# Will this change to a Trainium2 kernel pass its check?

The kernel runs 3 model parts in a row (gemma1b, dsv2, olmo1) on the 8 cores of one Trainium2 chip. It is written with Tile and Bass and kept as a source tree under src/, which a build step joins into one file. The check builds it, runs it in the instruction-level simulator with the race detector on, and compares the outputs with a reference. The source before the change passes.

## The change

~~~diff
--- a/src/common/kit.py
+++ b/src/common/kit.py
@@ -7,6 +7,7 @@
 from src.common.stream import Stream
 BF = mybir.dt.bfloat16
 F32 = mybir.dt.float32
+I32 = mybir.dt.int32
 ALU = mybir.AluOpType
 ACT = mybir.ActivationFunctionType
 X = mybir.AxisListType.X
--- a/src/common/stream.py
+++ b/src/common/stream.py
@@ -1,6 +1,8 @@
 from src.common.lanes import Mark
 def tiles(dram, k0, k1, p=128):
     return dram[p * k0 : p * k1, :].rearrange("(k p) c -> p k c", p=p)
+def columns(total, each):
+    return [slice(c, min(c + each, total)) for c in range(0, total, each)]
 class Stream:
     def __init__(self, k, depth=16):
         self.k, self.depth, self.count = k, depth, 0
--- a/src/dsv2/inputs.py
+++ b/src/dsv2/inputs.py
@@ -1,8 +1,8 @@
 import concourse.bass as bass
 from src.common.consts import Batch
 from src.common.kit import BF
-from src.common.stream import tiles
-from src.dsv2.config import FF, HIDDEN, PAD
+from src.common.stream import columns, tiles
+from src.dsv2.config import D, FF, HIDDEN, PAD
 def load_small(k):
     batch = Batch(k, k.pool, "dsv2_small")
     for name in ("cos", "sin"):
@@ -15,17 +15,18 @@
 def load_tiles(k, name, k0, k1, after=()):
     out = {"w_q": "d_wq_raw", "w_lift": "d_lift", "w_o": "d_wo"}[name]
     k.m.setdefault(("loaded", out), []).append(k.stream.load(k.sb[out][:, k0:k1, :], tiles(k.ins[f"dsv2_{name}"], k0, k1), after))
-def load_up(k, name, k0, k1, after):
-    out = k.sb[f"d_{name}"][:, FF * k0 : FF * k1].rearrange("p (k c) -> p k c", c=FF)
-    k.m.setdefault(f"d_{name}", []).append(k.stream.load(out, tiles(k.ins[f"dsv2_w_{name}"], k0, k1), after))
+def load_up(k, name, c, after):
+    out, c = k.sb[f"d_{name}"][:, 0 : FF * 16].rearrange("p (k c) -> p k c", c=FF), columns(FF, FF // 2)[c]
+    for k0 in (0, 8):
+        src = tiles(k.ins[f"dsv2_w_{name}"], k0, k0 + 8)[:, :, c]
+        k.m.setdefault(f"d_{name}", []).append(k.stream.load(out[:, k0 : k0 + 8, c], src, after))
 def pad(k, after):
     k.pool.wait(after)
     for name in ("d_gate", "d_up"):
         k.m["d_pad"] = k.pool.done(k.nc.gpsimd.memset(k.sb[name][:, 16 * FF : 16 * FF + PAD], 0.0))
-def load_down(k, k0, k1, after):
-    down, n, full = k.ins["dsv2_w_down"], HIDDEN[-1][1], min(k1, 5)
-    if k0 < full:
-        k.m.setdefault("d_down", []).append(k.stream.load(k.sb["d_down"][:, k0:full, :], tiles(down, k0, full), after))
-    if k1 == 6:
-        k.m.setdefault("d_down", []).append(k.stream.load(k.sb["d_down"][0:n, 5, :], down[640:684, :], after))
+def load_down(k, after):
+    down, n = k.ins["dsv2_w_down"], HIDDEN[-1][1]
+    for c in columns(D, 256):
+        k.m.setdefault("d_down", []).append(k.stream.load(k.sb["d_down"][:, 0:5, c], tiles(down, 0, 5)[:, :, c], after))
+    k.m["d_down"].append(k.stream.load(k.sb["d_down"][0:n, 5, :], down[640:684, :], after))
 
--- a/src/dsv2/lift.py
+++ b/src/dsv2/lift.py
@@ -2,7 +2,7 @@
 from src.common.norms import column_sums
 from src.common.ops import activate, mm, rsqrt, tt
 def _latents(k, g, j):
-    return k.sb[f"kvT{g}"][:, 0, 128 * j : 128 * j + 128]
+    return k.sb[f"kvT{g}"][:, 128 * j : 128 * j + 128]
 def latent_squares(k, g):
     k.m["lat_sq", g] = []
     for j in range(4):
--- a/src/dsv2/mlp.py
+++ b/src/dsv2/mlp.py
@@ -5,7 +5,7 @@
     (_, n), (h, c0), h0 = GROUPS[g], half(g), HIDDEN[j][0]
     k.pe.wait(k.m["d_pad"], k.m[w], k.m["xg", h], k.banks.free[bank])
     for kt in range(16):
-        t = mm(k, k.banks.acc(bank, 128, n), k.sb[w][:, FF * kt + h0 : FF * kt + h0 + 128], k.sb[f"xg{h}"][:, kt // 2, kt % 2, c0 : c0 + n],
+        t = mm(k, k.banks.acc(bank, 128, n), k.sb[w][:, FF * kt + h0 : FF * kt + h0 + 128], k.sb[f"xg{h}"][:, kt // 2, 128 * (kt % 2) + c0 : 128 * (kt % 2) + c0 + n],
                kt == 0, kt == 15, mark=kt == 15)
     return t
 def up_tile(k, g, j, banks):
@@ -36,16 +36,17 @@
     lane.wait(t)
     out = src[:, 4 * quad : 4 * quad + 4, i, :]
     e = k.banks.free[bank] = act_copy(k, out, y) if on_act else copy(k.dve, out, y)
-    if quad == 0:
-        k.m["d_y first", g] = e
-    else:
-        k.m["d_y", g, i] = k.exchange.scatter(sb[f"d_y_dst{g}"][:, :, i, :], src[:, :, i, :], "R p S t -> S p R t", after=[k.m["d_y first", g], e])
-def finish(k, g, i, bank):
+    k.m["d_y part", g, i, quad] = e
+    if i and quad:
+        parts = [k.m["d_y part", g, a, b] for a in (0, 1) for b in (0, 1)]
+        k.m["d_y", g] = k.exchange.scatter(sb[f"d_y_dst{g}"][:], src[:], "R p S i t -> S p R i t", after=parts)
+def finish(k, g, bank):
     sb, (c0, n) = k.sb, GROUPS[g]
-    y = k.banks.acc(bank, 128, n)
-    k.pe.wait(k.m["d_y", g, i], k.banks.free[bank])
+    y = k.banks.acc(bank, 128, 2 * n)
+    k.pe.wait(k.m["d_y", g], k.banks.free[bank])
     for r in range(8):
-        t = mm(k, y, k.c["ident"], sb[f"d_y_dst{g}"][:, r, i, :], r == 0, r == 7, mark=r == 7)
+        t = mm(k, y, k.c["ident"], sb[f"d_y_dst{g}"][:, r, :, :], r == 0, r == 7, mark=r == 7)
     k.dve.wait(t)
-    k.m["y1b", g, i] = k.banks.free[bank] = tt(k.dve, sb["y1b"][:, i, c0 : c0 + n], y, sb["x2"][:, i, c0 : c0 + n], ALU.add)
+    cols, y = slice(c0, c0 + n), y.rearrange("p (i t) -> p i t", i=2)
+    k.m["y1b", g] = k.banks.free[bank] = tt(k.dve, sb["y1b"][:, :, cols], y, sb["x2"][:, :, cols], ALU.add)
 
--- a/src/dsv2/out.py
+++ b/src/dsv2/out.py
@@ -1,5 +1,5 @@
 import concourse.bass as bass
-from src.common.kit import ALU, F32, X
+from src.common.kit import ALU, F32, I32, X
 from src.common.norms import over_tokens, squares
 from src.common.ops import copy, mm, rsqrt, tt
 from src.dsv2.config import YT
@@ -17,28 +17,28 @@
     shape = lambda a: a.rearrange("p (r o t) -> p r o t", r=8, o=1)
     dve.wait(k.m["d_out", g], k.m["gains"])
     for m in (0, 1):
-        x = sb[f"yT{g}"][:, :, bass.ds((k.dve_pid * 2 + m) % YT, 1), :]
+        x = sb[f"yr{g}"][:, :, bass.ds((k.dve_pid * 2 + m) % YT, 1), :]
         a = tt(dve, shape(sb["x2"][:, m, _cols(g)]), shape(k.banks.acc(bank, 128, 128, 128 * m)), x, ALU.add)
     k.banks.free[bank] = k.m["x2", g] = a
     dve.wait(a)
-    e = tt(dve, sb["xg_src"][:, g, :, :], sb["x2"][:, :, _cols(g)], over_tokens(k.g["d_m"], 128), ALU.mult)
-    before = [k.m["y0b", 2], k.m["y0_rows", 2].read if g else None]
-    k.m["xg", g] = k.exchange.gather(sb[f"xg{g}"][:], sb["xg_src"][:, g, :, :], "R p m t -> S p R m t", after=[e, *before])
+    e = tt(dve, sb["xg_src"][:, g, 0:256].rearrange("p (m t) -> p m t", m=2), sb["x2"][:, :, _cols(g)], over_tokens(k.g["d_m"], 128), ALU.mult)
+    k.m["xg_src", g] = e
     k.m["x2_sq", g] = squares(k, sb["x2"][:, :, _cols(g)], a, sb["x2_sq"][:, :, _cols(g)])
-def send_sums(k, g, bank):
-    sb, src = k.sb, k.sb.tiny(f"part_src{g}", [128, 1], F32)
-    sb.tiny(f"part{g}", [128, 8, 1], F32)
+def send(k, g, bank):
+    sb = k.sb
     k.pe.wait(k.m["x2_sq", g], k.m["ones"], k.banks.free[bank])
     for m in (0, 1):
         t = mm(k, k.banks.acc(bank, 128, 1), sb["x2_sq"][:, m, _cols(g)], sb["ones"][:, 0:1], m == 0, m == 1, mark=m == 1)
     k.dve.wait(t)
-    a = k.banks.free[bank] = copy(k.dve, src[:], k.banks.acc(bank, 128, 1))
-    k.m["part", g] = k.exchange.gather(sb[f"part{g}"][:], src[:], "R p c -> S p R c", after=[a])
+    a = k.banks.free[bank] = copy(k.dve, sb["xg_src"].bitcast(F32)[:, g, 128:129], k.banks.acc(bank, 128, 1))
+    before = [k.m["y0b", 2], k.m["y0_rows", 2].read if g else None]
+    k.m["xg", g] = k.exchange.gather(sb[f"xg{g}"].bitcast(I32)[:], sb["xg_src"].bitcast(I32)[:, g, :], "R p c -> S p R c", after=[a, k.m["xg_src", g], *before])
 def token_scales(k, g, bank):
     sb = k.sb
     total, scale = sb.tiny(f"x2_total{g}", [128, 1], F32), sb.tiny(f"x2_scale{g}", [128, 1], F32)
-    k.dve.wait(k.m["part", g])
-    a = k.dve.done(k.nc.vector.tensor_reduce(out=total[:], in_=sb[f"part{g}"][:].rearrange("p r c -> p c r"), axis=X, op=ALU.add))
+    k.dve.wait(k.m["xg", g])
+    parts = sb[f"xg{g}"].bitcast(F32)[:, :, 128:129].rearrange("p r c -> p c r")
+    a = k.dve.done(k.nc.vector.tensor_reduce(out=total[:], in_=parts, axis=X, op=ALU.add))
     k.act.wait(a, k.m["eps"])
     a = rsqrt(k, scale[:], scale[:], total[:], 1.0 / 2048, sb["eps"][:])
     k.pe.wait(a, k.m["ident_f"], k.banks.free[bank])
--- a/src/dsv2/plan.py
+++ b/src/dsv2/plan.py
@@ -6,8 +6,9 @@
         ("d_down", [128, 6, 2048], BF))
     row("C", 27264, ("d_wq_raw", [128, 16, 384], BF), ("d_wkv_raw", [128, 16, 192], BF))
     row("A", 0, ("d_gate", [128, 16 * FF + PAD], BF), ("d_up", [128, 16 * FF + PAD], BF))
-    at = row("D", 43712, *((f"yT{h}", [128, 8, 9, 16], BF) for h in (0, 1)), *((f"r{h}", [128, 8, 16], F32) for h in (0, 1)),
-             *((f"kvT{h}", [128, 2, 512], BF) for h in (0, 1)), *((f"kv_src{h}", [128, 2, 64], BF) for h in (0, 1)))
+    at = row("D", 43712, *((f"yr{h}", [128, 8, 11, 16], BF) for h in (0, 1)),
+             *((f"kvT{h}", [128, 512], BF) for h in (0, 1)), *((f"kv_src{h}", [128, 64], BF) for h in (0, 1)),
+             *((f"k_raw{h}", [128, 128], BF) for h in (0, 1)))
     row("D", at, ("qn", [128, 2, 256], BF), ("q_raw", [128, 256], BF), ("q_rot", [128, 256], BF), ("d_t1", [128, 128], F32),
         ("d_t2", [128, 128], F32), ("d_cosT", [128, 256], BF), ("d_sinT", [128, 256], BF), ("d_mix_src", [128, 2, 128], BF),
         ("k_rot", [128, 256], BF), ("kn", [128, 2, 256], BF), ("x2", [128, 2, 256], F32))
@@ -16,8 +17,8 @@
         ("d_probT0", [128, 2, 128], BF), ("d_v", [128, 2, 256], BF), ("d_mix0", [128, 8, 2, 128], BF))
     row("D", 8704, ("lat_sq1", [128, 4, 128], BF), ("lat_r1", [128, 128], F32), ("d_probn1", [128, 2, 256], BF), ("d_probT1", [128, 2, 256], BF))
     row("D", 13312, ("d_mix1", [128, 8, 2, 128], BF))
-    row("D", 17408, ("xg1", [128, 8, 2, 128], BF), ("d_prob1", [128, 2, 256], F32))
-    row("D", 27136, ("xg0", [128, 8, 2, 128], BF), ("xg_src", [128, 2, 2, 128], BF))
+    row("D", 17408, ("xg1", [128, 8, 258], BF), ("d_prob1", [128, 2, 256], F32))
+    row("D", 27136, ("xg0", [128, 8, 258], BF), ("xg_src", [128, 2, 258], BF))
     row("D", 12288, ("x2_sq", [128, 2, 256], BF))
     row("D", 0, ("r2", [128, 256], F32), ("d_a", [128, 6, 128], BF))
     row("D", 3584, ("y1_tok", [128, 2, 256], BF), *((f"d_hid{g}", [128, 6, n], BF) for g, (_, n) in enumerate(GROUPS)), ("y1b", [128, 2, 256], BF))
--- a/src/dsv2/project.py
+++ b/src/dsv2/project.py
@@ -1,33 +1,36 @@
 import concourse.bass as bass
-from src.common.kit import ALU
+from src.common.kit import ALU, F32
 from src.common.ops import mm, tt
 from src.dsv2.config import YT
+def y_of(k, g):
+    return k.sb[f"yr{g}"][:, :, 0:9, :]
+def r_of(k, g):
+    return k.sb[f"yr{g}"].bitcast(F32)[:].rearrange("p r a b -> p r (a b)")[:, :, 72:88]
 def latents(k, g, bank):
-    sb, out, y = k.sb, k.banks.acc(bank, 128, 128), k.sb[f"yT{g}"]
-    k.pe.wait(k.m["yT", g], k.m["d_wkv"], k.banks.free[bank])
-    for part in (0, 1):
-        for kt in range(YT):
-            w = sb["d_wkv"][:, kt, 64 * part : 64 * part + 128]
-            t = mm(k, out[:, 64 * part : 64 * part + 64], w, y[:, bass.ds(k.pe_parity * 4, 4), kt, :], kt == 0, kt == YT - 1, mark=kt == YT - 1)
-    parity = k.dve_pid % 2
-    k.dve.wait(t, k.m["r", g])
-    for part in (0, 1):
-        r, shape = sb[f"r{g}"][:, bass.ds(parity * 4, 4), :], lambda a: a.rearrange("p (a b) -> p a b", a=4)
-        e = tt(k.dve, shape(sb[f"kv_src{g}"][:, part, :]), shape(out[:, 64 * part : 64 * part + 64]), r, ALU.mult)
-    k.banks.free[bank] = e
-    out = sb[f"kvT{g}"][:].rearrange("p f (r t) -> p f r t", r=8)
-    k.m["kvT", g] = k.exchange.gather(out, sb[f"kv_src{g}"][:], "R p f t -> S p f R t", after=[e])
+    sb, out, y = k.sb, k.banks.acc(bank, 128, 192), y_of(k, g)
+    k.pe.wait(k.m["yr", g], k.m["d_wkv"], k.banks.free[bank])
+    for kt in range(YT):
+        mm(k, out[:, 0:64], sb["d_wkv"][:, kt, 0:128], y[:, bass.ds(k.pe_parity * 4, 4), kt, :], kt == 0, kt == YT - 1)
+    for kt in range(YT):
+        t = mm(k, out[:, 64:192], sb["d_wkv"][:, kt, 64:192], y[:, :, kt, :], kt == 0, kt == YT - 1, mark=kt == YT - 1)
+    k.dve.wait(t, k.m["yr", g])
+    quarter = lambda a: a.rearrange("p (a b) -> p a b", a=4)
+    e = tt(k.dve, quarter(sb[f"kv_src{g}"][:]), quarter(out[:, 0:64]), r_of(k, g)[:, bass.ds(k.dve_pid % 2 * 4, 4), :], ALU.mult)
+    k.m["kvT", g] = k.exchange.gather(sb[f"kvT{g}"][:].rearrange("p (r t) -> p r t", r=8), sb[f"kv_src{g}"][:], "R p t -> S p R t", after=[e])
+    every = lambda a: a.rearrange("p (a b) -> p a b", a=8)
+    k.m["k_raw", g] = k.banks.free[bank] = tt(k.dve, every(sb[f"k_raw{g}"][64:128, :]), every(out[64:128, 64:192]), r_of(k, g)[64:128], ALU.mult)
 def _cols(g):
     return slice(128 * g, 128 * g + 128)
 def query_tile(k, g, part, bank):
     sb = k.sb
-    k.pe.wait(k.m["yT", g], k.m["d_wq"], k.banks.free[bank])
+    k.pe.wait(k.m["yr", g], k.m["d_wq"], k.banks.free[bank])
     for kt in range(YT):
-        t = mm(k, k.banks.acc(bank, 128, 128), sb["d_wq"][:, kt, 128 * part : 128 * part + 128], sb[f"yT{g}"][:, :, kt, :],
+        t = mm(k, k.banks.acc(bank, 128, 128), sb["d_wq"][:, kt, 128 * part : 128 * part + 128], y_of(k, g)[:, :, kt, :],
                kt == 0, kt == YT - 1, mark=kt == YT - 1)
-    k.dve.wait(t, k.m["r", g])
+    k.dve.wait(t, k.m["yr", g])
     out = sb["q_raw"][:, _cols(g)] if part == 2 else sb["qn"][:, part, _cols(g)]
-    e = tt(k.dve, out, k.banks.acc(bank, 128, 128), sb[f"r{g}"][:].rearrange("p a b -> p (a b)"), ALU.mult)
+    by_core = lambda a: a.rearrange("p (a b) -> p a b", a=8)
+    e = tt(k.dve, by_core(out), by_core(k.banks.acc(bank, 128, 128)), r_of(k, g), ALU.mult)
     k.m["query", g, part] = k.banks.free[bank] = e
 def _rotate(k, out, raw, ready, bank, g, swap, twice=None):
     sb, dve, acc = k.sb, k.dve, k.banks.acc(bank, 128, 256)
@@ -46,6 +49,6 @@
     k.m["q_rot", g] = _rotate(k, k.sb["q_rot"][:, _cols(g)], k.sb["q_raw"][:, _cols(g)], k.m["query", g, 2], bank, g, k.c["swap64"])
 def rotate_keys(k, g, bank):
     rows = slice(64, 128)
-    raw = k.sb[f"kvT{g}"][rows, 1, 0:128]
-    k.m["k_rot", g] = _rotate(k, k.sb["k_rot"][:, _cols(g)], raw, k.m["kvT", g], bank, g, k.c["swap_twice"][rows, :], k.c["twice"][rows, :])
+    raw = k.sb[f"k_raw{g}"][rows, :]
+    k.m["k_rot", g] = _rotate(k, k.sb["k_rot"][:, _cols(g)], raw, k.m["k_raw", g], bank, g, k.c["swap_twice"][rows, :], k.c["twice"][rows, :])
 
--- a/src/dsv2/rows.py
+++ b/src/dsv2/rows.py
@@ -1,7 +1,7 @@
 from src.common.ops import copy, turn
 def rows(k, tile, bank):
     sb, cols = k.sb, slice(128 * tile, 128 * tile + 128)
-    k.pe.wait([k.m["y1b", g, m] for g in ((0, 1), (2,))[tile] for m in (0, 1)], k.banks.free[bank])
+    k.pe.wait([k.m["y1b", g] for g in ((0, 1), (2,))[tile]], k.banks.free[bank])
     for m in (0, 1):
         t = turn(k, k.banks.turn(bank, 128, 128, 128 * m), sb["y1b"][:, m, cols], k.c["ident"], mark=True)
     k.dve.wait(t)
--- a/src/gemma1b/finish.py
+++ b/src/gemma1b/finish.py
@@ -1,4 +1,4 @@
-from src.common.kit import ALU, F32
+from src.common.kit import ALU, F32, I32
 from src.common.norms import squares, token_scale
 from src.common.ops import act_copy, tt, turn
 from src.gemma1b.config import EACH, KT
@@ -7,27 +7,30 @@
 def start(k, g, bank):
     y, ready = total(k, g, bank)
     k.banks.free[bank] = norm_start(k, g, y, ready, k.g["g_m2"])
+def y0_of(k, g):
+    return k.sb[f"yr_src{g}"][:, 0:9, :]
 def end(k, g, bank):
-    sb, y = k.sb, k.sb[f"y0b{g}"][:]
+    sb, y = k.sb, y0_of(k, g)
     a = norm_end(k, g, bank)
     k.dve.wait(a)
     k.m["y0b", g] = k.m["norm free", g % 2] = tt(k.dve, y, sb[f"yg{g % 2}"][:], sb["x1"][:, :, own(g)], ALU.add)
     if g < 2:
-        k.m["yT", g] = k.exchange.gather(sb[f"yT{g}"][:], y, "R p k t -> S p R k t", after=[k.m["y0b", g]])
         k.m["y0 sq", g] = squares(k, y, k.m["y0b", g], sb[f"nsq{g % 2}"][:])
-def send_scale(k, g, bank):
-    sb, name = k.sb, f"r_src{g}"
+def send(k, g, bank):
+    sb, src = k.sb, k.sb[f"yr_src{g}"]
     ones = [sb["twos"][:] if kt < 7 else sb["ones"][:] for kt in range(KT)]
     ready = [k.m["y0 sq", g], k.m["twos"]]
-    a = k.m["norm free", g % 2] = token_scale(k, sb[f"nsq{g % 2}"][:], ready, sb.tiny(name, [128, EACH], F32)[:], 2048, bank, ones)
-    k.m["r", g] = k.exchange.gather(sb[f"r{g}"][:], sb[name][:], "R p t -> S p R t", after=[a])
+    scale = src.bitcast(F32)[:].rearrange("p a b -> p (a b)")[:, 72:88]
+    a = k.m["norm free", g % 2] = token_scale(k, sb[f"nsq{g % 2}"][:], ready, scale, 2048, bank, ones)
+    k.m["yr", g] = k.exchange.gather(sb[f"yr{g}"].bitcast(I32)[:].rearrange("p r a b -> p r (a b)"), src.bitcast(I32)[:].rearrange("p a b -> p (a b)"),
+                                      "R p f -> S p R f", after=[a, k.m["y0b", g]])
 def rows(k, g, banks):
     sb, done, before = k.sb, [], k.m.get("y0 read")
     k.pe.wait(k.m["y0b", g])
     for b, k0, k1 in ((banks[0], 0, 5), (banks[1], 5, 9)):
         k.pe.wait(k.banks.free[b])
         for kt in range(k0, k1):
-            t = turn(k, k.banks.turn(b, EACH, 128, 128 * (kt - k0)), sb[f"y0b{g}"][:, kt, :], k.c["ident"], mark=kt == k1 - 1)
+            t = turn(k, k.banks.turn(b, EACH, 128, 128 * (kt - k0)), y0_of(k, g)[:, kt, :], k.c["ident"], mark=kt == k1 - 1)
         k.act.wait(t, before)
         e = k.banks.free[b] = act_copy(k, sb["y0_tok"][:, 128 * k0 : 128 * k1], k.banks.turn(b, EACH, 128 * (k1 - k0)))
         done.append(e)
--- a/src/gemma1b/inputs.py
+++ b/src/gemma1b/inputs.py
@@ -1,7 +1,7 @@
 import numpy as np
 import concourse.bass as bass
 from src.common.consts import NEVER, Batch, inline
-from src.common.stream import tiles
+from src.common.stream import columns, tiles
 from src.gemma1b.config import FF, GROUPS, HIDDEN, KT, PAD, WINDOW
 def masks():
     out = []
@@ -24,10 +24,10 @@
     out = k.sb[name][:, FF * k0 : FF * k1].rearrange("p (k c) -> p k c", c=FF)
     k.m.setdefault(name, []).append(k.stream.load(out, tiles(k.ins[f"gemma1b_{name}"], k0, k1), after))
 def load_down(k, k0, k1, after=()):
-    down, n = k.ins["gemma1b_w_down"], HIDDEN[-1][1]
-    full = min(k1, 6)
-    if k0 < full:
-        k.m.setdefault("w_down", []).append(k.stream.load(k.sb["w_down"][:, k0:full, :], tiles(down, k0, full), after))
+    down, n, full = k.ins["gemma1b_w_down"], HIDDEN[-1][1], min(k1, 6)
+    for c in columns(1152, 288):
+        if k0 < full:
+            k.m.setdefault("w_down", []).append(k.stream.load(k.sb["w_down"][:, k0:full, c], tiles(down, k0, full)[:, :, c], after))
     if k1 == 7:
         k.m.setdefault("w_down", []).append(k.stream.load(k.sb["w_down"][0:n, 6, :], down[768:864, :], after))
 def pad(k):
--- a/src/gemma1b/plan.py
+++ b/src/gemma1b/plan.py
@@ -18,7 +18,7 @@
     for slot in (0, 1):
         at = row("D", at, (f"nsq{slot}", [128, KT, EACH], BF), (f"yg{slot}", [128, KT, EACH], F32), (f"x1g{slot}", [128, KT, EACH], F32))
     for g in range(GROUPS):
-        at = row("D", at, (f"h_src{g}", [128, KT, EACH], BF), (f"y0b{g}", [128, KT, EACH], BF))
+        at = row("D", at, (f"h_src{g}", [128, KT, EACH], BF), (f"yr_src{g}", [128, KT + 2, EACH], BF))
     at = row("D", at, ("y0_tok", [16, 1152], BF))
     assert at <= 43712
     for g in range(GROUPS):
--- a/src/olmo1/project.py
+++ b/src/olmo1/project.py
@@ -10,7 +10,7 @@
     k.m["o_rot"] = stt(dve, sb.tiny("o_rot", [128, 128], BF)[:], k.c["swap128"], k.g["sin"], temp[:], ALU.mult, ALU.add)
     k.m["ones_f"] = k.pool.done(k.nc.gpsimd.memset(sb.tiny("ones_f", [128, 1], F32)[:], 1.0))
 def send(k):
-    k.m["y1T"] = k.exchange.gather(k.sb["y1T"][:], k.sb["y1b"][:, :, 0:48], "R p m t -> S p R m t", after=[k.m["y1b", 0, 0], k.m["y1b", 0, 1]])
+    k.m["y1T"] = k.exchange.gather(k.sb["y1T"][:], k.sb["y1b"][:, :, 0:48], "R p m t -> S p R m t", after=[k.m["y1b", 0]])
 def center(k, bank):
     sb, y = k.sb, k.sb["y1T"][:].rearrange("p r m t -> p (r m) t")
     mean, t = column_sums(k, bank, [y[:, j, :] for j in range(16)], sb["over2048"][:], [k.m["y1T"], k.m["over2048"]])
--- a/src/schedule.py
+++ b/src/schedule.py
@@ -68,29 +68,29 @@
     attend.scores(k, 1, 3)
     qkv.values(k, 2)
     turn_x.own_x(k, 6)
+    inputs.load_down(k, 0, 2, k.pe.last)
     attend.turn_probs(k, 0, 4)
     attend.turn_probs(k, 1, 5)
     attend.mix(k, 7)
 def gemma1b_out(k):
     consts.turn_gains(k, 6)
     fold.turn_tables(k, 7)
-    inputs.load_down(k, 0, 3, k.m["mix"])
+    d_inputs.load_kv(k, [k.m["mix"], k.m["kr", "q", 1], k.m["xo"]])
+    for k0 in (0, 8):
+        d_inputs.load_tiles(k, "w_q", k0, k0 + 8)
     out.w_o(k, 0)
     for g in range(3):
         out.residual(k, g, (1, 6, 7)[g], 0)
     act_tables.use(k, "gelu")
 def stream_for_dsv2(k):
     done = [k.m["x1", 2], k.m["y_attn"]]
-    inputs.load_down(k, 3, 7, k.m["hT", 0])
-    d_inputs.load_kv(k, [k.m["kr", "q", 1], k.m["xo"]])
-    for k0 in (0, 8):
-        d_inputs.load_tiles(k, "w_q", k0, k0 + 8)
+    inputs.load_down(k, 2, 7, k.m["hT", 0])
     d_inputs.load_tiles(k, "w_lift", 0, 4)
     d_inputs.load_tiles(k, "w_o", 0, 16)
     d_inputs.pad(k, done)
-    for name in ("gate", "up"):
-        for k0 in (0, 4, 8, 12):
-            d_inputs.load_up(k, name, k0, k0 + 4, done)
+    for half in (0, 1):
+        for name in ("gate", "up"):
+            d_inputs.load_up(k, name, half, done)
 UP = ((0, 2), (1, 3))
 def gemma1b_down(k, g, banks=(0, 1, 2)):
     for c in range(3):
@@ -99,28 +99,25 @@
     up = lambda g, j: mlp.up_tile(k, g, j, UP[j % 2])
     for j in range(7):
         up(0, j)
+        for i in {1: (0, 1), 2: (2, 3), 3: (4, 5), 4: (6, 7), 5: (8,)}.get(j, ()):
+            fold.fold_tile(k, "wkv", i)
+    fold.fold_tile(k, "wq", 0)
     gemma1b_down(k, 0, (4, 5, 6))
-    for i in range(5):
-        fold.fold_tile(k, "wkv", i)
-    up(1, 0), up(1, 1)
-    for i in range(5, 9):
-        fold.fold_tile(k, "wkv", i)
-    up(1, 2)
-    act_tables.use(k, "exp")
+    for j in range(3):
+        up(1, j)
+        fold.fold_tile(k, "wq", 2 * j + 1), fold.fold_tile(k, "wq", 2 * j + 2)
+    act_tables.use(k, "exp")
+    up(1, 3)
     finish.start(k, 0, 7)
-    up(1, 3)
+    up(1, 4)
     finish.end(k, 0, 4)
-    up(1, 4)
-    finish.send_scale(k, 0, 5)
+    up(1, 5)
+    finish.send(k, 0, 5)
     act_tables.use(k, "gelu")
-    fold.fold_tile(k, "wq", 0), fold.fold_tile(k, "wq", 1)
-    up(1, 5)
-    fold.fold_tile(k, "wq", 2), fold.fold_tile(k, "wq", 3)
     up(1, 6)
+    fold.fold_tile(k, "wq", 7), fold.fold_tile(k, "wq", 8)
     act_tables.use(k, "exp")
     gemma1b_down(k, 1)
-    for i in range(4, 9):
-        fold.fold_tile(k, "wq", i)
     fold.fold_lift(k)
 def queries(k, g, banks):
     for part, bank in zip((2, 0, 1), banks):
@@ -130,6 +127,7 @@
     late = lambda j: mlp.late_tile(k, 2, j, UP[j % 2])
     project.latents(k, 0, 4)
     queries(k, 0, (5, 6, 7))
+    project.rotate_keys(k, 0, 4)
     late(0)
     finish.start(k, 1, 4)
     lift.latent_squares(k, 0)
@@ -138,8 +136,7 @@
     lift.keys(k, 0, 0, 6)
     lift.keys(k, 0, 1, 7)
     lift.latent_scales(k, 0, 4)
-    finish.send_scale(k, 1, 5)
-    project.rotate_keys(k, 0, 4)
+    finish.send(k, 1, 5)
     lift.values(k, 0, 5)
     lift.scale_keys(k, 0, 0, 6)
     lift.scale_keys(k, 0, 1, 7)
@@ -154,6 +151,7 @@
     late(5)
     project.latents(k, 1, 4)
     queries(k, 1, (5, 6, 7))
+    project.rotate_keys(k, 1, 4)
     late(6)
     act_tables.use(k, "gelu")
     mlp.late_act(k, 2)
@@ -163,7 +161,6 @@
     lift.keys(k, 1, 0, 6)
     lift.keys(k, 1, 1, 7)
     lift.latent_scales(k, 1, 4)
-    project.rotate_keys(k, 1, 3)
     lift.values(k, 1, 5)
     lift.scale_keys(k, 1, 0, 6)
     lift.scale_keys(k, 1, 1, 7)
@@ -176,15 +173,14 @@
     finish.end(k, 2, 3)
     d_out.residual(k, 0, 4)
     d_attend.turn_probs(k, 1, 0, 5)
+    d_out.send(k, 0, 0)
     d_attend.turn_probs(k, 1, 1, 4)
-    d_out.send_sums(k, 0, 0)
     d_attend.mix(k, 1, 0, 6)
     d_attend.mix(k, 1, 1, 7)
     finish.rows(k, 2, (2, 3))
     o_project.prepare(k)
 def stream_for_olmo1(k):
-    for k0 in (0, 2, 4):
-        d_inputs.load_down(k, k0, k0 + 2, k.m["folded"])
+    d_inputs.load_down(k, k.m["folded"])
     k.m["kT free"] = k.m["up done", 2]
     for c in (0, 1):
         o_inputs.load_keys(k, c, [k.m["query", 1, 1], k.m["down", 2]])
@@ -206,7 +202,7 @@
     d_out.w_o(k, 1, 4)
     d_out.residual(k, 1, 4)
     up(0, 3), up(0, 4)
-    d_out.send_sums(k, 1, 5)
+    d_out.send(k, 1, 5)
     up(0, 5)
     act_tables.use(k, "silu")
     d_mlp.act(k, 0)
@@ -216,8 +212,7 @@
     up(1, 1)
     turn_keys(k, (4, 5), 2, 3)
     up(1, 2)
-    for i in (0, 1):
-        d_mlp.finish(k, 0, i, 6 + i)
+    d_mlp.finish(k, 0, 6)
     o_project.send(k)
     up(1, 3)
     turn_keys(k, (4, 5), 4, 5)
@@ -246,8 +241,7 @@
     o_attend.turn_scores(k, 4, 5, 6)
     up(2, 3)
     o_attend.softmax(k, 5, 6)
-    for i in (0, 1):
-        d_mlp.finish(k, 1, i, 7)
+    d_mlp.finish(k, 1, 7)
     rows.rows(k, 0, 7)
     up(2, 4)
     o_attend.turn_probs(k, 5, 6)
@@ -261,8 +255,7 @@
     down(2, 1, 2, 3)
     for name, arrival in (("y0_rows0", k.m["y0_rows", 0]), ("y0_rows1", k.m["y0_rows", 1]), ("y0_rows2", k.m["y0_rows", 2]), ("y1_all0", k.m["y1_rows", 0])):
         k.finished.output(k.sp, name, arrival)
-    for i in (0, 1):
-        d_mlp.finish(k, 2, i, 6 + i)
+    d_mlp.finish(k, 2, 6)
     rows.rows(k, 1, 5)
 def run(k):
     gemma1b_attention(k)
~~~

## Review

The change merges several gathers, moves SBUF rows in src/dsv2/plan.py and src/gemma1b/plan.py, and reorders src/schedule.py. Which files does the source tree hold, so that the memory placement and stream code can be opened?

~~~text
$ wc -l src/*
    1 src/NAME
  206 src/build.py
    3 src/common/act_tables.py
   35 src/common/arena.py
   10 src/common/banks.py
   71 src/common/consts.py
   28 src/common/exchange.py
   17 src/common/finished.py
   33 src/common/kit.py
   29 src/common/lanes.py
   23 src/common/norms.py
   28 src/common/ops.py
   21 src/common/softmax.py
   16 src/common/stream.py
    7 src/common/warm.py
   28 src/dsv2/attend.py
    8 src/dsv2/config.py
   42 src/dsv2/fold.py
   30 src/dsv2/inputs.py
   37 src/dsv2/lift.py
   50 src/dsv2/mlp.py
   47 src/dsv2/out.py
   26 src/dsv2/plan.py
   50 src/dsv2/project.py
    9 src/dsv2/rows.py
   35 src/gemma1b/attend.py
    9 src/gemma1b/config.py
   35 src/gemma1b/finish.py
   49 src/gemma1b/inputs.py
   61 src/gemma1b/mlp.py
   43 src/gemma1b/out.py
   28 src/gemma1b/plan.py
   57 src/gemma1b/qkv.py
   18 src/gemma1b/tables.py
   45 src/gemma1b/turn_x.py
   32 src/main.py
   57 src/olmo1/attend.py
    3 src/olmo1/config.py
   14 src/olmo1/inputs.py
   14 src/olmo1/keys.py
   19 src/olmo1/out.py
   15 src/olmo1/plan.py
   46 src/olmo1/project.py
  278 src/schedule.py
 1713 total
~~~

The listing showed 44 source files, among them src/common/arena.py and the plan files. The change replaces the tiles yT, r, y0b and part with yr, yr_src and wider xg rows. What does src/common/arena.py do with a row, and what does it check or order between rows that share bytes?

~~~text
$ cat -n src/common/arena.py | sed -n '1,35p'
1	from concourse import mybir
2	BASE = 16512
3	ZONES = {"CONST": (0, 8192), "A": (8192, 46080), "B": (54272, 49152), "C": (103424, 47232), "D": (150656, 62176)}
4	SIZE = {mybir.dt.bfloat16: 2, mybir.dt.float32: 4}
5	class Arena:
6	    def __init__(self, nc):
7	        self.nc, self.tensors, self.tiny_at = nc, {}, ZONES["CONST"][0]
8	        self.used = set()
9	        nc.alloc_sbuf_tensor("arena", [128, sum(size for _, size in ZONES.values()) // 2], mybir.dt.bfloat16)
10	    def put(self, name, shape, dtype, zone, at):
11	        size = SIZE[dtype]
12	        for n in shape[1:]:
13	            size *= n
14	        start, room = ZONES[zone]
15	        assert at % 32 == 0 and at + size <= room, (name, zone, at, size, room)
16	        self.tensors[name] = self.nc.alloc_sbuf_tensor_at(name, list(shape), dtype, offset=BASE + start + at)
17	        return self.tensors[name]
18	    def tiny(self, name, shape, dtype):
19	        size = SIZE[dtype]
20	        for n in shape[1:]:
21	            size *= n
22	        at, self.tiny_at = self.tiny_at, self.tiny_at + (size + 31) // 32 * 32
23	        self.used.add(name)
24	        return self.put(name, shape, dtype, "CONST", at)
25	    def row(self, zone, at, *items):
26	        for name, shape, dtype in items:
27	            size = SIZE[dtype]
28	            for n in shape[1:]:
29	                size *= n
30	            self.put(name, shape, dtype, zone, at)
31	            at += (size + 31) // 32 * 32
32	        return at
33	    def __getitem__(self, name):
34	        self.used.add(name)
35	        return self.tensors[name]
~~~

src/common/arena.py shows that areas are fixed offsets, that put asserts only a 32-byte multiple and the end of the area, and that it orders nothing between rows. At which offsets does src/dsv2/plan.py place its tiles in areas A, C and D before the change?

~~~text
$ cat -n src/dsv2/plan.py | sed -n '1,26p'
1	from src.common.kit import BF, F32
2	from src.dsv2.config import FF, GROUPS, PAD
3	def place(k):
4	    row = k.sb.row
5	    row("C", 0, ("d_wq", [128, 9, 384], BF), ("d_wkv", [128, 9, 192], BF), ("d_lift", [128, 4, 512], BF), ("d_wo", [128, 16, 256], BF),
6	        ("d_down", [128, 6, 2048], BF))
7	    row("C", 27264, ("d_wq_raw", [128, 16, 384], BF), ("d_wkv_raw", [128, 16, 192], BF))
8	    row("A", 0, ("d_gate", [128, 16 * FF + PAD], BF), ("d_up", [128, 16 * FF + PAD], BF))
9	    at = row("D", 43712, *((f"yT{h}", [128, 8, 9, 16], BF) for h in (0, 1)), *((f"r{h}", [128, 8, 16], F32) for h in (0, 1)),
10	             *((f"kvT{h}", [128, 2, 512], BF) for h in (0, 1)), *((f"kv_src{h}", [128, 2, 64], BF) for h in (0, 1)))
11	    row("D", at, ("qn", [128, 2, 256], BF), ("q_raw", [128, 256], BF), ("q_rot", [128, 256], BF), ("d_t1", [128, 128], F32),
12	        ("d_t2", [128, 128], F32), ("d_cosT", [128, 256], BF), ("d_sinT", [128, 256], BF), ("d_mix_src", [128, 2, 128], BF),
13	        ("k_rot", [128, 256], BF), ("kn", [128, 2, 256], BF), ("x2", [128, 2, 256], F32))
14	    row("D", 60096, ("fold", [128, 384], F32))
15	    row("D", 0, ("lat_sq0", [128, 4, 128], BF), ("lat_r0", [128, 128], F32), ("d_prob0", [128, 2, 128], F32), ("d_probn0", [128, 2, 128], BF),
16	        ("d_probT0", [128, 2, 128], BF), ("d_v", [128, 2, 256], BF), ("d_mix0", [128, 8, 2, 128], BF))
17	    row("D", 8704, ("lat_sq1", [128, 4, 128], BF), ("lat_r1", [128, 128], F32), ("d_probn1", [128, 2, 256], BF), ("d_probT1", [128, 2, 256], BF))
18	    row("D", 13312, ("d_mix1", [128, 8, 2, 128], BF))
19	    row("D", 17408, ("xg1", [128, 8, 2, 128], BF), ("d_prob1", [128, 2, 256], F32))
20	    row("D", 27136, ("xg0", [128, 8, 2, 128], BF), ("xg_src", [128, 2, 2, 128], BF))
21	    row("D", 12288, ("x2_sq", [128, 2, 256], BF))
22	    row("D", 0, ("r2", [128, 256], F32), ("d_a", [128, 6, 128], BF))
23	    row("D", 3584, ("y1_tok", [128, 2, 256], BF), *((f"d_hid{g}", [128, 6, n], BF) for g, (_, n) in enumerate(GROUPS)), ("y1b", [128, 2, 256], BF))
24	    row("D", 8704, *((f"d_y_src{g}", [128, 8, 2, n], BF) for g, (_, n) in enumerate(GROUPS)))
25	    row("D", 32768, *((f"d_y_dst{g}", [128, 8, 2, n], BF) for g, (_, n) in enumerate(GROUPS)))
26	    row("B", 24576, ("y1_all0", [128, 8, 256], BF), ("y1_all1", [128, 8, 256], BF))
~~~

src/dsv2/plan.py shows fold placed at 60096 while x2 follows a running offset. Which gemma1b tiles lie in area D at 0 to 62176, and where?

~~~text
$ cat -n src/gemma1b/plan.py | sed -n '1,28p'
1	from src.common.kit import BF, F32
2	from src.gemma1b.config import EACH, FF, GROUPS, KT, OWN, PAD
3	BLOCK = 8704
4	def place(k):
5	    row = k.sb.row
6	    row("A", 0, ("x_tok", [128, 3, 1152], BF), ("xT", [128, 9, 384], BF), ("w_k", [128, 9, 256], BF), ("w_v", [128, 9, 256], BF),
7	        ("w_q", [128, 9, 256], BF), ("w_o", [128, 8, 1152], BF))
8	    row("B", 0, ("w_gate", [128, KT * FF + PAD], BF), ("w_up", [128, KT * FF + PAD], BF), ("w_down", [128, 7, 1152], BF))
9	    row("C", 22656, ("junk", [128, 3, 1152], BF), ("x48", [48, 1152], BF))
10	    at = row("D", 0, ("mask", [128, 2, 384], BF), ("cos", [128, 3, 128], BF), ("sin", [128, 3, 128], BF), ("head_gains", [1, 512], BF),
11	             ("ck", [128, 3, 256], F32), ("sk", [128, 3, 256], F32), ("cq", [128, 2, 256], F32), ("sq", [128, 2, 256], F32),
12	             ("kT", [128, 2, 384], BF), ("qT", [128, 2, 192], BF), ("v", [128, 3, 256], BF), ("t1", [128, 2, 256], F32),
13	             ("t2", [128, 2, 256], F32), ("kr", [128, 2, 256], BF), ("prob", [128, 2, 384], F32), ("probn", [128, 2, 384], BF),
14	             ("probT", [128, 3, 192], BF))
15	    at = row("D", at, ("mix_src", [128, 8, 2, 24], BF), ("mix", [128, 8, 2, 24], BF), ("cos_q", [128, 2, 128], BF), ("sin_q", [128, 2, 128], BF))
16	    assert at <= 32768
17	    at = row("D", 32768, ("xo", [128, KT, OWN], BF), ("x1", [128, KT, OWN], F32))
18	    for slot in (0, 1):
19	        at = row("D", at, (f"nsq{slot}", [128, KT, EACH], BF), (f"yg{slot}", [128, KT, EACH], F32), (f"x1g{slot}", [128, KT, EACH], F32))
20	    for g in range(GROUPS):
21	        at = row("D", at, (f"h_src{g}", [128, KT, EACH], BF), (f"y0b{g}", [128, KT, EACH], BF))
22	    at = row("D", at, ("y0_tok", [16, 1152], BF))
23	    assert at <= 43712
24	    for g in range(GROUPS):
25	        row("D", BLOCK * g, (f"hT{g}", [128, 8, KT, EACH], BF), (f"hid{g}", [128, 7, 128], BF), (f"y_src{g}", [128, 8, KT, EACH], BF),
26	            (f"y_dst{g}", [128, 8, KT, EACH], BF))
27	    row("D", BLOCK * 2 + 2304 + 1792, ("gate2", [128, 7, 128], BF))
28	    row("D", BLOCK * GROUPS, ("act1", [128, 2, 128], BF))
~~~

src/gemma1b/plan.py answered: gemma1b ends by 43712. The dsv2 area D rows end near 62144 and olmo1 tiles may share them. Which tiles does src/olmo1/plan.py place, in which areas and at which offsets?

~~~text
$ cat -n src/olmo1/plan.py | sed -n '1,15p'
1	from src.common.kit import BF, F32
2	def place(k):
3	    row = k.sb.row
4	    row("B", 0, ("o_kT", [128, 96, 128], BF), ("o_w", [128, 16, 768], BF))
5	    row("B", 24576 + 8192, ("y2_all", [48, 8, 256], BF))
6	    row("C", 0, ("o_keys", [128, 2, 16, 128], BF))
7	    at = row("C", 0, ("o_v0", [128, 64, 128], BF), ("y1T", [128, 8, 2, 48], BF), ("o_c", [128, 16, 48], BF), ("o_sq", [128, 16, 48], BF),
8	             ("o_mix", [128, 8, 2, 48], BF))
9	    assert at <= 22656
10	    row("D", 43712, ("o_v1", [128, 32, 128], BF), ("o_wo", [128, 16, 256], BF))
11	    at = row("D", 40960, ("o_e", [96, 128], F32), ("o_p", [96, 128], BF), ("o_pT", [128, 96], BF), ("o_qk", [128, 4, 48], BF),
12	             ("o_vT", [128, 96], F32), ("o_q", [128, 96], BF), ("o_qxk", [128, 96], F32))
13	    assert at <= 43712
14	    row("D", 25600, ("o_cg", [128, 16, 48], BF))
15	    row("D", 31232, ("o_s", [128, 96], F32))
~~~

src/olmo1/plan.py answered: olmo1 puts o_v1 at 43712 and o_wo after it (8192 bytes each, ending at 60096). The old x2 began at 60096 (53952 + 6144); the new row gives 52160 + 6144 = 58304, inside o_wo. The hazard is x2 under o_wo. When does src/schedule.py load o_wo?

~~~text
$ cat -n src/schedule.py | sed -n '240,278p'
240	    turn_keys(k, (6, 7), 10, 11)
241	    for part in (2, 3, 4, 5, 0, 1):
242	        o_inputs.load_values(k, part, [k.m["d_out", 1], k.m["xg", 1], k.m["keys read", 5] if part == 0 else None])
243	    o_inputs.load_wo(k, ())
244	    o_attend.scores(k, 0, 96, 4)
245	    up(2, 2)
246	    o_attend.turn_scores(k, 4, 5, 6)
247	    up(2, 3)
248	    o_attend.softmax(k, 5, 6)
249	    for i in (0, 1):
250	        d_mlp.finish(k, 1, i, 7)
251	    rows.rows(k, 0, 7)
252	    up(2, 4)
253	    o_attend.turn_probs(k, 5, 6)
254	    o_attend.mix(k, 0, 96, 4)
255	    up(2, 5)
256	    act_tables.use(k, "silu")
257	    d_mlp.act(k, 2)
258	    o_out.w_o(k, 4)
259	    down(2, 0)
260	    o_out.rows(k, 5)
261	    down(2, 1, 2, 3)
262	    for name, arrival in (("y0_rows0", k.m["y0_rows", 0]), ("y0_rows1", k.m["y0_rows", 1]), ("y0_rows2", k.m["y0_rows", 2]), ("y1_all0", k.m["y1_rows", 0])):
263	        k.finished.output(k.sp, name, arrival)
264	    for i in (0, 1):
265	        d_mlp.finish(k, 2, i, 6 + i)
266	    rows.rows(k, 1, 5)
267	def run(k):
268	    gemma1b_attention(k)
269	    gemma1b_out(k)
270	    stream_for_dsv2(k)
271	    gemma1b_mlp(k)
272	    dsv2_attention(k)
273	    stream_for_olmo1(k)
274	    dsv2_mlp_and_olmo1(k)
275	    k.finished.output(k.pool, "y2_all", k.m["y2_rows"])
276	    k.finished.output(k.pool, "y1_all1", k.m["y1_rows", 1])
277	    k.pool.wait(k.exchange.all_read)
278	    k.finished.end()
~~~

src/schedule.py lines 241 to 266 answered: load_wo at 243 follows load_values on d_out 1, xg 1 and keys read 5, while finish of groups 1 and 2, which read x2, stand at 249 and 264. A further hazard: o_vT over the moved y0_tok. Which DMA pieces does src/olmo1/inputs.py issue for o_wo, and with what waits?

~~~text
$ cat -n src/olmo1/inputs.py | sed -n '1,14p'
1	from src.common.stream import tiles
2	from src.olmo1.config import CHUNK
3	def load_keys(k, chunk, after):
4	    h, b = divmod(CHUNK * chunk, 48)
5	    k.m["keys", chunk] = k.stream.load(k.sb["o_keys"][:, chunk % 2], k.ins["olmo1_k_past"][b : b + CHUNK, h, :, :].rearrange("b s e -> s b e"), after)
6	def load_projection(k, i, k0, k1, after):
7	    out, name = k.sb["o_w"][:, k0:k1, 256 * i : 256 * i + 256], "qkv"[i]
8	    k.m.setdefault(("o_w", i), []).append(k.stream.load(out, tiles(k.ins[f"olmo1_w_{name}"], k0, k1), after))
9	def load_values(k, part, after):
10	    h, b = divmod(CHUNK * part, 48)
11	    out = k.sb["o_v0"][:, CHUNK * part : CHUNK * part + CHUNK, :] if part < 4 else k.sb["o_v1"][:, CHUNK * (part - 4) : CHUNK * (part - 3), :]
12	    k.m.setdefault("o_v", []).append(k.stream.load(out, k.ins["olmo1_v_past"][b : b + CHUNK, h, :, :].rearrange("b s e -> s b e"), after))
13	def load_wo(k, after):
14	    k.m["o_wo"] = k.stream.load(k.sb["o_wo"][:], tiles(k.ins["olmo1_w_o"], 0, 16), after)
~~~

src/olmo1/inputs.py line 14 answered: load_wo is one DMA over the whole of o_wo with whatever waits it is given, and src/schedule.py line 243 gives it none. Whether that DMA is ordered with reads of x2 depends on the stream and its issuing engine. What engine and waits does src/common/stream.py use?

~~~text
$ cat -n src/common/stream.py | sed -n '1,16p'
1	from src.common.lanes import Mark
2	def tiles(dram, k0, k1, p=128):
3	    return dram[p * k0 : p * k1, :].rearrange("(k p) c -> p k c", p=p)
4	class Stream:
5	    def __init__(self, k, depth=16):
6	        self.k, self.depth, self.count = k, depth, 0
7	        self.ring = [k.tc.alloc_semaphore(f"stream{i}") for i in range(depth)]
8	    def load(self, out, in_, after=()):
9	        sp = self.k.sp
10	        sp.wait(after)
11	        turn, slot = divmod(self.count, self.depth)
12	        self.count += 1
13	        if turn:
14	            sp.wait(Mark(self.ring[slot], 16 * turn))
15	        sp.eng.dma_start(out=out, in_=in_).then_inc(self.ring[slot], 16)
16	        return Mark(self.ring[slot], 16 * (turn + 1))
~~~

src/common/stream.py answered: sp waits on the given marks and the slot's last use, then starts the DMA, so nothing of finish is waited for. The x2 hazard stands as a DMA write against a DVE read. xg1 now ends at 21536, 32 bytes into y_src2 at 21504. What orders d_prob1 against the read of y_src2 in src/dsv2/attend.py?

~~~text
$ cat -n src/dsv2/attend.py | sed -n '1,28p'
1	from src.common.ops import act_copy, copy, mm, turn
2	from src.common.softmax import row_softmax
3	from src.dsv2.config import SCALE
4	def scores(k, g, h, bank):
5	    sb, rot, keys, q = k.sb, slice(64 * h, 64 * h + 64), 128 * (g + 1), slice(128 * g, 128 * g + 128)
6	    k.pe.wait([(k.m["kn", i, h], k.m["k_rot", i]) for i in range(g + 1)], k.m["query", g, h], k.m["q_rot", g], k.banks.free[bank])
7	    s = k.banks.acc(bank, 128, keys)
8	    mm(k, s, sb["qn"][:, h, q], sb["kn"][:, h, 0:keys], True, False)
9	    mm(k, s, sb["q_rot"][rot, q], sb["k_rot"][rot, 0:keys], False, False)
10	    t = mm(k, s[:, keys - 128 : keys], k.c["ident"], k.c["tri"], False, True, mark=True)
11	    k.act.wait(k.m["y", 2].read if g else None)
12	    k.m["d_prob", g, h], k.banks.free[bank] = row_softmax(k, f"d{g}{h}", [(s, sb[f"d_prob{g}"][:, h, :], sb[f"d_probn{g}"][:, h, :])], t, SCALE)
13	def turn_probs(k, g, h, bank):
14	    sb = k.sb
15	    k.pe.wait(k.m["d_prob", g, h], k.banks.free[bank])
16	    for b in range(g + 1):
17	        t = turn(k, k.banks.turn(bank, 128, 128, 128 * b), sb[f"d_probn{g}"][:, h, 128 * b : 128 * b + 128], k.c["ident"], mark=b == g)
18	    k.dve.wait(t)
19	    k.m["d_probT", g, h] = k.banks.free[bank] = copy(k.dve, sb[f"d_probT{g}"][:, h, :], k.banks.turn(bank, 128, 128 * (g + 1)))
20	def mix(k, g, h, bank):
21	    sb, out = k.sb, k.banks.acc(bank, 128, 128)
22	    k.pe.wait(k.m["d_probT", g, h], [k.m["d_v", i] for i in range(g + 1)], k.banks.free[bank])
23	    for b in range(g + 1):
24	        t = mm(k, out, sb["d_v"][:, b, 128 * h : 128 * h + 128], sb[f"d_probT{g}"][:, h, 128 * b : 128 * b + 128], b == 0, b == g, mark=b == g)
25	    k.act.wait(t, k.m["d_mix", 0].read if g else None)
26	    e = k.banks.free[bank] = act_copy(k, sb["d_mix_src"][:, h, :], out)
27	    if h:
28	        k.m["d_mix", g] = k.exchange.gather(sb[f"d_mix{g}"][:], sb["d_mix_src"][:], "R p h t -> S p R h t", after=[e, k.m["y0b", 2] if g else None])
~~~

src/dsv2/attend.py line 11 answered: ACT waits for the read mark of y 2 before d_prob1. xg0 now ends at 31264, inside o_s at 31232. Which engine writes o_s, after which waits, and does anything there wait for o_wo?

~~~text
$ cat -n src/olmo1/attend.py | sed -n '1,57p'
1	from src.common.kit import ACT, ALU, F32
2	from src.common.ops import activate, copy, mm, rowmax, ts, tt, turn
3	from src.olmo1.config import PAIRS, SCALE
4	def scores(k, first, last, bank):
5	    k.pe.wait(k.m["o_q"], k.m["o_kT"], k.banks.free[bank] if first == 0 else None)
6	    for pair in range(first, last):
7	        k.m["o_S"] = mm(k, k.banks.acc(bank, 128, 1, pair), k.sb["o_kT"][:, pair, :], k.sb["o_q"][:, pair : pair + 1], True, True, mark=pair == last - 1)
8	def turn_scores(k, s_bank, bank, new_bank):
9	    sb = k.sb
10	    k.dve.wait(k.m["o_S"])
11	    a = k.banks.free[s_bank] = copy(k.dve, sb["o_s"][:], k.banks.acc(s_bank, 128, PAIRS))
12	    k.pe.wait(k.m["o_qxk"], k.m["ones_f"], k.banks.free[new_bank])
13	    k.m["o_new"] = mm(k, k.banks.acc(new_bank, PAIRS, 1), sb["o_qxk"][:], sb["ones_f"][:], True, True, mark=True)
14	    k.pe.wait(a, k.m["ident_f"], k.banks.free[bank])
15	    k.m["o_s"] = turn(k, k.banks.acc(bank, PAIRS, 128), sb["o_s"][:], sb["ident_f"][:], mark=True)
16	def softmax(k, bank, new_bank):
17	    sb, dve = k.sb, k.dve
18	    s, new = k.banks.acc(bank, PAIRS, 128), k.banks.acc(new_bank, PAIRS, 1)
19	    top, e_new, total, w = (sb.tiny(f"o_{n}", [PAIRS, 1], F32) for n in ("top", "e_new", "total", "w_new"))
20	    dve.wait(k.m["o_s"], k.m["o_new"])
21	    a = rowmax(k, top[:], s)
22	    dve.wait(a)
23	    a = tt(dve, top[:], top[:], new, ALU.max)
24	    dve.wait(a)
25	    a = ts(dve, top[:], top[:], -SCALE, ALU.mult)
26	    k.act.wait(a)
27	    activate(k, sb["o_e"][:], s, ACT.Exp, scale=SCALE, bias=top[:], accum=total[:])
28	    a = activate(k, e_new[:], new, ACT.Exp, scale=SCALE, bias=top[:])
29	    k.banks.free[bank] = k.banks.free[new_bank] = a
30	    dve.wait(a)
31	    a = tt(dve, total[:], total[:], e_new[:], ALU.add)
32	    dve.wait(a)
33	    a = dve.done(k.nc.vector.reciprocal(total[:], total[:]))
34	    dve.wait(a)
35	    k.m["o_p"] = ts(dve, sb["o_p"][:], sb["o_e"][:], total[:], ALU.mult)
36	    k.m["o_w_new"] = tt(dve, w[:], e_new[:], total[:], ALU.mult)
37	def turn_probs(k, bank, new_bank):
38	    sb = k.sb
39	    k.pe.wait(k.m["o_p"], k.banks.free[bank])
40	    t = turn(k, k.banks.turn(bank, 128, PAIRS), sb["o_p"][:], k.c["ident"][0:PAIRS, 0:PAIRS], mark=True)
41	    k.dve.wait(t)
42	    k.m["o_pT"] = k.banks.free[bank] = copy(k.dve, sb["o_pT"][:], k.banks.turn(bank, 128, PAIRS))
43	    k.pe.wait(k.m["o_w_new"], k.banks.free[new_bank])
44	    w = k.banks.acc(new_bank, 128, PAIRS)
45	    t = mm(k, w, sb["o_w_new"][:].to_broadcast([PAIRS, 128]), sb["ident_f"][0:PAIRS, 0:PAIRS], True, True, mark=True)
46	    k.dve.wait(t, k.m["o_vT"], k.m["o_qxk"])
47	    k.m["o_new v"] = k.banks.free[new_bank] = tt(k.dve, sb["o_qxk"][:], sb["o_vT"][:], w, ALU.mult)
48	def mix(k, first, last, bank):
49	    sb, out = k.sb, k.banks.acc(bank, 128, PAIRS)
50	    k.pe.wait(k.m["o_pT"], k.m["o_v"], k.banks.free[bank] if first == 0 else None)
51	    for pair in range(first, last):
52	        v = sb["o_v0"][:, pair, :] if pair < 64 else sb["o_v1"][:, pair - 64, :]
53	        t = mm(k, out[:, pair : pair + 1], v, sb["o_pT"][:, pair : pair + 1], True, True, mark=pair == last - 1)
54	    if last == PAIRS:
55	        k.dve.wait(k.m["o_new v"], t)
56	        a = k.banks.free[bank] = tt(k.dve, sb["o_q"][:], out, sb["o_qxk"][:], ALU.add)
57	        k.m["o_mix"] = k.exchange.gather(sb["o_mix"][:].rearrange("p r h b -> p r (h b)"), sb["o_q"][:], "R p f -> S p R f", after=[a])
~~~

src/olmo1/attend.py answered: o_s is written by DVE after o_S from PE, behind the PE reads of xg0, and the first wait on o_v there is in mix, after finish of group 1; nothing there waits for o_wo. The last DMA guard is keys read 5. Which instruction sets it in src/olmo1/keys.py, and could it follow finish of group 1?

~~~text
$ cat -n src/olmo1/keys.py | sed -n '1,14p'
1	from src.common.ops import act_copy, copy, turn
2	from src.olmo1.config import CHUNK
3	def turn_half(k, chunk, part, bank, on_act):
4	    sb = k.sb
5	    k.pe.wait(k.m["keys", chunk], k.banks.free[bank])
6	    for i in range(8):
7	        t = turn(k, k.banks.turn(bank, 128, 128, 128 * i), sb["o_keys"][:, chunk % 2, 8 * part + i, :], k.c["ident"], mark=i == 7)
8	    k.m["keys read", chunk] = t
9	    pair = CHUNK * chunk + 8 * part
10	    out, src = sb["o_kT"][:, pair : pair + 8, :].rearrange("p a s -> p (a s)"), k.banks.turn(bank, 128, 1024)
11	    lane = k.act if on_act else k.dve
12	    lane.wait(t, k.m["kT free"])
13	    e = k.banks.free[bank] = act_copy(k, out, src) if on_act else copy(k.dve, out, src)
14	    k.m.setdefault("o_kT", []).append(e)
~~~

src/olmo1/keys.py line 8 answered: keys read 5 is a PE turn issued at src/schedule.py line 240, ahead of finish of group 1 at line 249. So the o_wo load has no wait on the last reads of x2, and the new x2 lies under o_wo. Does the check report a data race?

## Verdict

1. The src/dsv2/plan.py row at D 43712 shrinks: yr 2 x 2816, kvT 2 x 1024, kv_src 2 x 128 and k_raw 2 x 256 end at 52160, where the old row ended at 53952. After 6144 bytes from qn to kn, x2 moves from 60096 to 58304 and ends at 60352.
2. src/olmo1/plan.py line 10 is unchanged: o_v1 43712 to 51904, o_wo 51904 to 60096. Before, x2 began where o_wo ended; now 1792 bytes are shared.
3. load_wo (schedule line 243) has no waits of its own; sp stands behind d_out 1, xg 1, keys read 5 (a PE turn, line 240) and its stream slots.
4. finish of group 1 (line 249) has DVE read x2 tokens 48 to 127: 58496 to 58816 and 59520 to 59840, both inside o_wo. The sp waits do not cover it, and src/olmo1/attend.py first waits for o_v in mix, later. This should fire as a race; the later read by group 2 would likely also see weights.
5. Closed: xg1 over y_src2; o_s over xg0 (src/olmo1/attend.py lines 10 and 11).
6. o_vT over the moved y0_tok: the pool wait on y0_rows 2 read in send precedes o_project.send, so likely closed; the writer's own waits were not opened.

Forecast: data race.

## The check

~~~text
tile_stack_gemma1b_dsv2_olmo1.py: 42 modules, 1555 lines
E   concourse.bass_interp.WorkerRaceCondition: Worker process crashed during simulation: 1 (exit code 1), 3 (exit code 1), 5 (exit code 1)
E   Worker 1 raised bass_rust.RaceCondition: Single-core race (core 0)
E   READ(timed_kernel/x2_182) without proper synchronization with prior op WRITE(timed_kernel/o_wo_226) that updates stream4 to 80, but this READ only waited on stream4 >= 64. The prior op is SDMA packets on HWDGE queue of SP (qSPDynamicHW) engines 0,1,2,3,4,5,6,7,8,9,10,11,12,13,14,15 (#68 on engine 0).
E   Prior Instruction I-3617 :  SP DMACopy wait:S[stream4]>=64 out=[dt.bfloat16@timed_kernel/o_wo_226_set:[[4096, 128], [256, 16], [1, 256]]] in=[dt.bfloat16@olmo1_w_o_set:[[1024, 32], [32768, 16], [1, 1024]]] queue=qSPDynamicHW mode=Copy oob_is_err=True cce_op=AluOpType.bypass single_packet=False dst_dge_shape=(262144, 4, 512, 16, 1048576, 32, 0, 1) ant_dge_precooked=False  update:S[stream4]+=16 layer=timed_kernel
E   Current Instruction I-3822 : DVE TensorTensor wait:S[lane_pe]>=264 out=[dt.bfloat16@timed_kernel/y1b_207_set+48:[[512, 128], [256, 2], [1, 80]]] in=[dt.float32@bank7_set:[[512, 128], [1, 160]], dt.float32@timed_kernel/x2_182_set+48:[[512, 128], [256, 2], [1, 80]]] op=AluOpType.add  update:S[lane_dve]++1 layer=timed_kernel
E   Prior WRITE AP: PhysicalAccessPattern(ap=[[16384, 32], [256, 16], [4096, 4], [1, 256]], offset=0, dtype=dt.bfloat16, dynamic_ap_info=None, memref='timed_kernel/o_wo_226', memsetref='timed_kernel/o_wo_226_set', shape_register=None, bass_ap=None)
E   Current READ AP: PhysicalAccessPattern(ap=[[512, 128], [256, 2], [1, 80]], offset=48, dtype=dt.float32, dynamic_ap_info=None, memref='timed_kernel/x2_182', memsetref='timed_kernel/x2_182_set', shape_register=None, bass_ap=None)
E   Shadow view of prior WRITE:2334
E   Shadow view of current READ:2343
E   Prior Instruction Traceback:
E     File "test_sim_stack_gemma1b_dsv2_olmo1.py", line 1161, in test_tile_stack_gemma1b_dsv2_olmo1
E       _rtest()
E     File "test_sim_stack_gemma1b_dsv2_olmo1.py", line 867, in test_tile_stack_gemma1b_dsv2_olmo1
E       _ret = tile_stack_gemma1b_dsv2_olmo1_kernel(tc, ins, outs)
E     File "src/main.py:25, in tile_stack_gemma1b_dsv2_olmo1_kernel
E       schedule__run(k)
E     File "src/schedule.py:267, in schedule__run
E       schedule__dsv2_mlp_and_olmo1(k)
E     File "src/schedule.py:238, in schedule__dsv2_mlp_and_olmo1
E       olmo1_inputs__load_wo(k, ())
E     File "src/olmo1/inputs.py:14, in olmo1_inputs__load_wo
E       k.m["o_wo"] = k.stream.load(k.sb["o_wo"][:], common_stream__tiles(k.ins["olmo1_w_o"], 0, 16), after)
E     File "src/common/stream.py:17, in load
E       sp.eng.dma_start(out=out, in_=in_).then_inc(self.ring[slot], 16)
E   Current Instruction Traceback:
E     File "test_sim_stack_gemma1b_dsv2_olmo1.py", line 1161, in test_tile_stack_gemma1b_dsv2_olmo1
E       _rtest()
E     File "test_sim_stack_gemma1b_dsv2_olmo1.py", line 867, in test_tile_stack_gemma1b_dsv2_olmo1
E       _ret = tile_stack_gemma1b_dsv2_olmo1_kernel(tc, ins, outs)
E     File "src/main.py:25, in tile_stack_gemma1b_dsv2_olmo1_kernel
E       schedule__run(k)
E     File "src/schedule.py:267, in schedule__run
E       schedule__dsv2_mlp_and_olmo1(k)
E     File "src/schedule.py:244, in schedule__dsv2_mlp_and_olmo1
E       dsv2_mlp__finish(k, 1, 7)
E     File "src/dsv2/mlp.py:51, in dsv2_mlp__finish
E       k.m["y1b", g] = k.banks.free[bank] = common_ops__tt(k.dve, sb["y1b"][:, :, cols], y, sb["x2"][:, :, cols], common_kit__ALU.add)
E     File "src/common/ops.py:14, in common_ops__tt
E       return lane.done(lane.eng.tensor_tensor(out=out, in0=a, in1=b, op=op))
E   caused by RuntimeError: in instruction I-3822: OpDebugInfo(OpDebugInfoData { op_name: None, tensorizer_id: None, filename: Some("tile_stack_gemma1b_dsv2_olmo1.py"), lineno: Some(287), bass_funcname: Some("common_ops__tt"), kernel_name: Some("test_tile_stack_gemma1b_dsv2_olmo1:timed_kernel"), 
E   (The other workers' errors are in this exception's `raised`, and on stderr.)
1 failed
~~~

## Finding the cause

The check answered yes: core 0 raised RaceCondition, x2 read by the DVE tensor_tensor of finish for group 1 against the o_wo DMA, as forecast. Workers 1, 3 and 5 raised. Do the printed messages in check.log name another pair of tensors besides o_wo and x2?

~~~text
$ grep -rnE '(READ|WRITE)\(timed_kernel|uninitialized|potentially conflicting|Worker [0-9]+ raised' check.log
222:E   Worker 1 raised bass_rust.RaceCondition: Single-core race (core 0)
223:E   READ(timed_kernel/x2_182) without proper synchronization with prior op WRITE(timed_kernel/o_wo_226) that updates stream4 to 80, but this READ only waited on stream4 >= 64. The prior op is SDMA packets on HWDGE queue of SP (qSPDynamicHW) engines 0,1,2,3,4,5,6,7,8,9,10,11,12,13,14,15 (#68 on engine 0).
~~~

check.log answered: line 223 names one pair, the x2 read against the o_wo write, and no other pair is among the printed matches. The patch puts x2 back at 60096 in its own row. Does the check pass once x2 no longer lies under o_wo?

The message names the DVE read of x2 by finish of group 1 (I-3822) and the o_wo DMA write on stream4 (I-3617), with no wait to 80 between them. In src/dsv2/plan.py the change shrinks the row at D 43712, so it ends at 52160 where it ended at 53952, and x2, last in the row that follows, slides from 60096 to 58304. src/olmo1/plan.py line 10 still puts o_wo at 51904 to 60096, sharing 1792 bytes with x2. load_wo carries no wait of its own, and sp stands behind d_out 1, xg 1 and keys read 5, which do not cover the x2 reads of finish. The old offset kept x2 just past o_wo.

~~~diff
--- a/src/dsv2/plan.py
+++ b/src/dsv2/plan.py
@@ -11,7 +11,8 @@
              *((f"k_raw{h}", [128, 128], BF) for h in (0, 1)))
     row("D", at, ("qn", [128, 2, 256], BF), ("q_raw", [128, 256], BF), ("q_rot", [128, 256], BF), ("d_t1", [128, 128], F32),
         ("d_t2", [128, 128], F32), ("d_cosT", [128, 256], BF), ("d_sinT", [128, 256], BF), ("d_mix_src", [128, 2, 128], BF),
-        ("k_rot", [128, 256], BF), ("kn", [128, 2, 256], BF), ("x2", [128, 2, 256], F32))
+        ("k_rot", [128, 256], BF), ("kn", [128, 2, 256], BF))
+    row("D", 60096, ("x2", [128, 2, 256], F32))
     row("D", 60096, ("fold", [128, 384], F32))
     row("D", 0, ("lat_sq0", [128, 4, 128], BF), ("lat_r0", [128, 128], F32), ("d_prob0", [128, 2, 128], F32), ("d_probn0", [128, 2, 128], BF),
         ("d_probT0", [128, 2, 128], BF), ("d_v", [128, 2, 256], BF), ("d_mix0", [128, 8, 2, 128], BF))
~~~

The check likely passes. x2 lies at 60096 to 62144, past the end of o_wo and inside the 62176 bytes of area D. It shares bytes with fold as before the change. The merged gathers and the smaller rows stay.

~~~text
tile_stack_gemma1b_dsv2_olmo1.py: 42 modules, 1556 lines
Relative error of output 0 in the simulator: 4.993e-03
Relative error of output 1 in the simulator: 6.614e-03
Relative error of output 2 in the simulator: 7.559e-03
1 passed
~~~

## Why

In src/dsv2/plan.py the change shortened the row at D 43712, so x2, placed by running offset, slid from 60096 to 58304. src/olmo1/plan.py still put o_wo at 51904 to 60096, so the two shared 1792 bytes. load_wo was given no waits of its own, and it stands before finish of group 1 in src/schedule.py. The run raised RaceCondition: the DVE read of x2 in finish of group 1 had waited on stream4 only to 64, while the o_wo DMA raises it to 80. Moving x2 back to 60096, the patch's one change, let the check pass. The runs do not show whether the later read by group 2 would fail.

With load_wo given no waits of its own throughout, the check passed where x2 began at the end of o_wo and failed where x2 began inside it.

Read before the verdict: src/common/arena.py:1-35, src/dsv2/plan.py:1-26, src/gemma1b/plan.py:1-28, src/olmo1/plan.py:1-15, src/schedule.py:240-278, src/olmo1/inputs.py:1-14, src/common/stream.py:1-16, src/dsv2/attend.py:1-28, src/olmo1/attend.py:1-57, src/olmo1/keys.py:1-14.
